# Will this change to a Trainium2 kernel pass its check?

The kernel runs 3 model parts in a row (fnetl, yuan, dsdec) on the 8 cores of one Trainium2 chip. It is written with Tile and Bass and kept as a source tree under src/, which a build step joins into one file. The check builds it, runs it in the instruction-level simulator with the race detector on, and compares the outputs with a reference. The source before the change passes.

## The change

~~~diff
--- a/src/common/order.py
+++ b/src/common/order.py
@@ -18,4 +18,10 @@
 def run(job):
     for _ in job:
         pass
+def together(*jobs):
+    jobs = list(jobs)
+    while jobs:
+        for job in list(jobs):
+            if next(job, None) is None:
+                jobs.remove(job)
 
--- a/src/common/setup.py
+++ b/src/common/setup.py
@@ -21,7 +21,7 @@
     k.ident = k.sb["ident"]
     consts.identity(k.nc, k.ident[:])
     for name in ("thin0", "thin1"):
-        k.nc.vector.memset(k.sb["land." + name][:], 0.0)
+        k.nc.gpsimd.memset(k.sb["land." + name][:], 0.0)
 def run(k):
     nc = k.nc
     nc.gpsimd.memset(k.sb["zeros"][:], 0.0)
--- a/src/common/stream.py
+++ b/src/common/stream.py
@@ -1,6 +1,23 @@
 from dataclasses import dataclass
 RING = 24
 DMA = 16
+PIECE = 512
+def pieces(dst, src):
+    n = dst.shape[-1]
+    cuts = -(-n // PIECE)
+    cols = [slice(c * n // cuts, (c + 1) * n // cuts) for c in range(cuts)]
+    return [(dst[(slice(None),) * (len(dst.shape) - 1) + (c,)], src[(slice(None),) * (len(src.shape) - 1) + (c,)]) for c in cols]
+def tiles(ap):
+    return ap.rearrange("(k p) n -> p k n", p=128)
+def down_parts(t, w, half):
+    out = []
+    for u in range(2):
+        full = w[u * half : u * half + 256, :].rearrange("(b p) n -> p b n", p=128)
+        out += pieces(t[:, u, :2, :], full) + pieces(t[: half - 256, u, 2, :], w[u * half + 256 : (u + 1) * half, :])
+    return out
+def gate_up_parts(t, gate, up, half, u):
+    cols = slice(u * half, (u + 1) * half)
+    return [(t[:, :, i, :], tiles(w[:, cols])) for i, w in enumerate((gate, up))]
 @dataclass
 class Load:
     buf: str
--- a/src/common/thin_mlp.py
+++ b/src/common/thin_mlp.py
@@ -2,9 +2,9 @@
 from src.common.types import ACT, ALU, GROUP, GROUPS, P
 def blocks(half):
     return [(b, min(P, half - b)) for b in range(0, half, P)]
-def gate_up(k, xT, w, half, bank):
+def gate_up(k, xT, w, bank):
     ps = k.ps.take(bank)
-    thin.project(k, ps, xT, lambda kt: [w[:, kt, g // 2, (g % 2) * half : (g % 2 + 1) * half] for g in range(GROUPS)])
+    thin.project(k, ps, xT, lambda kt: [w[g % 2][:, kt, g // 2, :] for g in range(GROUPS)])
     return ps
 def hidden(k, ps, half, rstd, s, hid):
     low, high = slice(0, 64), slice(64, P)
--- a/src/common/vectors.py
+++ b/src/common/vectors.py
@@ -1,6 +1,7 @@
 from dataclasses import dataclass
 from src.common.arena import Buf
 from src.common.steps import STEP
+from src.common.stream import Load
 from src.common.types import BF16, F32, GROUP, P
 @dataclass
 class Row:
@@ -26,32 +27,37 @@
     return [
         Buf("vrow", (P, 1024), BF16, 0, STEP["norm1"]),
         Buf("vsel", (P, 5, P), BF16, 0, STEP["norm1"]),
-        Buf("vecs", (TOTAL, P), BF16, 0, STEP["dft"]),
+        Buf("vecs", (TOTAL - OWN[1], P), BF16, 0, STEP["norm1"]),
+        Buf("vown", (OWN[1], P), BF16, 0, STEP["norm1"]),
         Buf("cols", (P, TOTAL), F32, 0, end),
     ]
-def load(k):
-    nc, vrow, vecs = k.nc, k.sb["vrow"], k.sb["vecs"]
-    at = 0
-    for name, n in COLUMNS:
-        src, dst = k.ins[name][:].flatten(), vecs[at : at + n, :]
-        if name.startswith("dsdec"):
-            dst, src = dst.rearrange("k (c p) -> k c p", p=32), src.partition_broadcast(4).unsqueeze(0)
-        else:
-            src = src.rearrange("(k p) -> k p", p=P)
-        nc.scalar.dma_start(out=dst, in_=src)
-        at += n
-    for r in ROWS:
-        src = k.ins[r.name][:].flatten().rearrange("(k c) -> k c", c=r.cols)
-        nc.scalar.dma_start(out=vrow[r.row : r.row + r.rows, r.at : r.at + r.cols], in_=src)
+def loads():
+    def as_columns(t, ins):
+        out, at = [], 0
+        for name, n in COLUMNS:
+            src, dst = ins[name][:].flatten(), t[at : at + n, :]
+            if name.startswith("dsdec"):
+                dst, src = dst.rearrange("k (c p) -> k c p", p=32), src.partition_broadcast(4).unsqueeze(0)
+            else:
+                src = src.rearrange("(k p) -> k p", p=P)
+            out.append((dst, src))
+            at += n
+        return out
+    def as_rows(t, ins):
+        views = [(r, ins[r.name][:].flatten().rearrange("(k c) -> k c", c=r.cols)) for r in ROWS]
+        return [(t[r.row : r.row + r.rows, r.at : r.at + r.cols], src) for r, src in views]
+    return [Load("vecs", as_columns, 0), Load("vrow", as_rows, 0)]
 def load_own(k):
     name, n = OWN
     pid = k.nc.scalar.partition_id()
     src = k.ins[name][:].rearrange("(k p) -> k p", p=P)
-    k.nc.scalar.dma_start(out=k.sb["vecs"][TOTAL - n : TOTAL, :], in_=src[k.bass.ds(pid * n, n), :])
+    k.nc.scalar.dma_start(out=k.sb["vown"][:, :], in_=src[k.bass.ds(pid * n, n), :])
 def columns(k):
     nc, cols = k.nc, k.sb["cols"]
-    ps = k.ps.flip((0, 1))
-    nc.tensor.transpose(ps[:, :TOTAL], k.sb["vecs"][:, :], k.ident[:TOTAL, :TOTAL])
+    ps, n = k.ps.flip((0, 1)), OWN[1]
+    first = TOTAL - n
+    nc.tensor.transpose(ps[:, :first], k.sb["vecs"][:, :], k.ident[:first, :first])
+    nc.tensor.transpose(ps[:, first:TOTAL], k.sb["vown"][:, :], k.ident[:n, :n])
     nc.vector.tensor_copy(cols[:], ps[:, :TOTAL])
     k.cols, at = {}, 0
     for name, n in COLUMNS:
--- a/src/dsdec/finish.py
+++ b/src/dsdec/finish.py
@@ -35,7 +35,7 @@
     return rstd
 def mlp(k, rstd, banks):
     sb = k.sb
-    ps = thin_mlp.gate_up(k, sb["d.xT"], sb["d.wgu"], HALF, banks[0])
+    ps = thin_mlp.gate_up(k, sb["d.xT"], (sb["d.wgu0"], sb["d.wgu1"]), banks[0])
     thin_mlp.hidden(k, ps, HALF, rstd, sb["d.s"], sb["d.hid"])
     thin_mlp.turn_hidden(k, sb["d.hid"], sb["d.hidT"], HALF, banks[1])
     ps = thin_mlp.down(k, sb["d.hidT"], sb["d.wd"], HALF, banks[2])
--- a/src/dsdec/plan.py
+++ b/src/dsdec/plan.py
@@ -1,8 +1,7 @@
 from src.common.arena import Buf
 from src.common.steps import STEP
-from src.common.stream import Load
+from src.common.stream import Load, down_parts, gate_up_parts, pieces, tiles
 from src.common.types import BF16, CORES, F32, P
-from src.yuan.plan import down_parts, tiles
 from src.dsdec.config import CC, HALF, HEADS, KV, LAT, PAD, ROT, ROW, S, SEQS, SI
 BLOCKS = 3
 ROWS = SEQS * PAD
@@ -27,8 +26,9 @@
         b("uv", (P, CC, HEADS * P), BF16, "sum", "mix"),
         b("turner", (P, P), BF16, "norm1", "query"),
         b("wo", (P, HEADS, 2048), BF16, "query", "mix"),
-        b("wgu", (P, 16, 2, 2 * HALF), BF16, "last", "end"),
-        b("wd", (P, 2, BLOCKS, 2048), BF16, "gate", "end"),
+        b("wgu0", (P, 16, 2, HALF), BF16, "mix", "end"),
+        b("wgu1", (P, 16, 2, HALF), BF16, "mix", "end"),
+        b("wd", (P, 2, BLOCKS, 2048), BF16, "mix", "end"),
         b("ga", (P, 512), BF16, "start", "query"),
         b("gm", (P, 512), BF16, "start", "gate"),
         b("gc", (SEQS, LAT), BF16, "start", "attend"),
@@ -73,11 +73,11 @@
     def cache(b, step):
         for name in ("lat", "rot"):
             past = f"dsdec_{name}_past"
-            load(f"{name}{b}", lambda t, ins, past=past: [(t[:], ins[past][b].rearrange("(p i) c -> p i c", p=P))], step)
+            load(f"{name}{b}", lambda t, ins, past=past: [(t[:], tiles(ins[past][b]))], step)
     def heads(name):
         return lambda t, ins: [(t[:], ins["dsdec_" + name][:, :, :].rearrange("(k p) h e -> p k (h e)", p=P))]
     def whole(name):
-        return lambda t, ins: [(t[:], tiles(ins["dsdec_" + name][:, :]))]
+        return lambda t, ins: pieces(t[:], tiles(ins["dsdec_" + name][:, :]))
     load("uk", heads("w_uk"), "att")
     load("wq", whole("w_q"), "att")
     cache(0, "o")
@@ -86,7 +86,8 @@
     load("uv", heads("w_uv"), "sum")
     cache(2, "query")
     load("wo", whole("w_o"), "query")
-    load("wd", lambda t, ins: down_parts(t, ins["dsdec_w_down"], HALF), "gate")
-    load("wgu", lambda t, ins: [(t[:, :, i, :], tiles(ins["dsdec_" + n][:, :])) for i, n in enumerate(("w_gate", "w_up"))], "last")
+    for u in range(2):
+        load(f"wgu{u}", lambda t, ins, u=u: gate_up_parts(t, ins["dsdec_w_gate"], ins["dsdec_w_up"], HALF, u), "mix")
+    load("wd", lambda t, ins: down_parts(t, ins["dsdec_w_down"], HALF), "mix")
     return out
 
--- a/src/fnetl/dft.py
+++ b/src/fnetl/dft.py
@@ -18,10 +18,7 @@
             nc.tensor.transpose(ps[:, t * ROWS : (t + 1) * ROWS], rows[:, i, t * P : (t + 1) * P], k.ident[:ROWS, :ROWS])
         out = tT[:, :, i * ROWS : (i + 1) * ROWS]
         view = ps[:, : TI * ROWS].rearrange("p (t r) -> p t r", t=TI)
-        if i == 0:
-            nc.vector.tensor_copy(out, view)
-        else:
-            nc.scalar.mul(out, view, -1.0)
+        nc.vector.tensor_scalar_mul(out, view, 1.0 - 2.0 * i)
 def positions(k):
     nc, tT, aT = k.nc, k.sb["f.tT"], k.sb["f.aT"]
     ps = [k.ps.take(b, cols=4 * P) for b in range(2, 6)]
--- a/src/fnetl/norm1.py
+++ b/src/fnetl/norm1.py
@@ -13,7 +13,6 @@
         copy(k.sb["f.src1"][:, i], view[:, :, base : base + HALF])
     for par in BASE:
         send(k, par)
-    residual(k, mean, rstd)
 def turned(k):
     xhat = k.sb["f.xhat"]
     ps = k.ps.flip((0,))
@@ -37,8 +36,9 @@
             nc.vector.tensor_scalar_mul(w[:, d, :], w[:, d, :], gain[:, d : d + 1])
 def send(k, par):
     k.ex.gather(k.sb["f.x1T." + par][:], k.sb["f.src1"][:, list(BASE).index(par)], "R p k t -> S p R k t")
-def residual(k, mean, rstd):
-    v, res = k.sb["f.v"], k.sb["f.res"]
+def residual(k):
+    v, res, small = k.sb["f.v"], k.sb["f.res"], k.sb["f.small"]
+    mean, rstd = small[:ROWS, 0:1], small[:ROWS, 2:3]
     norms.centered_gain(k.nc, res[:], v[:], mean, k.sb["f.gain1"][:])
     norms.scaled_bias(k.nc, res[:], res[:], rstd, k.sb["f.bias"][:])
 
--- a/src/fnetl/plan.py
+++ b/src/fnetl/plan.py
@@ -1,6 +1,7 @@
+from src.common import vectors
 from src.common.arena import Buf
 from src.common.steps import STEP
-from src.common.stream import Load
+from src.common.stream import Load, pieces, tiles
 from src.common.types import BF16, F32, P
 from src.fnetl.config import BASE, DK, HALF, HK, ROWS, T, TI, TILES, TOKENS
 X1 = {"odd": "land.bulk0", "even": "land.thin0"}
@@ -56,12 +57,11 @@
     load("rows", own_tables)
     for i in range(TI):
         load(f"x{i}", lambda t, ins, i=i: [(t[:], ins["fnetl_x"][i * P : (i + 1) * P, :])])
+    out.extend(vectors.loads())
     for i in range(DK // 2):
         for buf, table in (("cosd", "fnetl_cos_d"), ("sind", "fnetl_sin_d")):
             load(f"{buf}{i}", lambda t, ins, i=i, table=table: [(t[:], tiles(ins[table][2 * i * P : 2 * (i + 1) * P, :]))])
-    load("wup", lambda t, ins: [(t[:], tiles(ins["fnetl_w_m0up"][:, :]))])
-    load("wdn", lambda t, ins: [(t[:], tiles(ins["fnetl_w_m0down"][:, :]))])
+    load("wup", lambda t, ins: pieces(t[:], tiles(ins["fnetl_w_m0up"][:, :])))
+    load("wdn", lambda t, ins: pieces(t[:], tiles(ins["fnetl_w_m0down"][:, :])))
     return out
-def tiles(ap):
-    return ap.rearrange("(k p) n -> p k n", p=P)
 
--- a/src/schedule.py
+++ b/src/schedule.py
@@ -1,7 +1,9 @@
+import itertools
 from concourse import bass
 from src.common import exchange, order, setup, vectors
 from src.common.kit import Kit
 from src.common.steps import STEP
+from src.common.types import ACT
 from src.dsdec import attend as dsdec_attend
 from src.dsdec import cache, finish, newtoken, query
 from src.dsdec import plan as dsdec_plan
@@ -27,63 +29,66 @@
             yuan(k)
             dsdec(k)
 def begin(k):
-    vectors.load(k)
+    dft.tables(k)
     dft.own_rows(k)
     vectors.load_own(k)
     setup.run(k)
-    dft.tables(k)
     dft.positions(k)
+def fnet(k):
+    norm1.run(k, dft.features(k))
+    k.stream.pump(STEP["norm1"])
     vectors.columns(k)
-def fnet(k):
-    mixed = dft.features(k)
+    norm1.fold(k, 2)
     vectors.run(k)
-    norm1.fold(k, 2)
-    norm1.run(k, mixed)
-    k.stream.pump(STEP["norm1"])
+    norm1.residual(k)
     prepare.masks(k)
     prepare.swap(k)
     cache.pads(k)
     cache.rotation(k)
-    prepare.tables(k, 1)
-    prepare.fold(k)
-    order.run(mlp.up(k, "odd", (0, 1, 2, 3)))
-    k.stream.pump(STEP["down"])
-    order.run(mlp.down(k, "odd", (0, 1, 2, 3)))
+    k.warm(3)
+    fold = prepare.fold(k)
+    order.together(mlp.up(k, "odd", (0, 1, 2, 3)), itertools.islice(fold, 4))
+    order.together(mlp.down(k, "odd", (0, 1, 2, 3)), itertools.islice(fold, 3))
+    order.run(fold)
+    k.stream.pump(STEP["norm2"])
     order.run(mlp.up(k, "even", FILL))
-    parts = norm2.sums(k, "odd", (0, 1))
-    norm2.run(k, "odd", parts)
+    norm2.run(k, "odd", norm2.sums(k, "odd", (0, 1)))
     k.filler.add("down.even", mlp.down(k, "even", FILL))
     k.filler.fill(3.5)
     handover.send(k, (2, 3))
     k.filler.finish("down.even")
-    k.warm(3)
+    prepare.tables(k, 0)
+    k.warm(5)
 def yuan(k):
     qkv.run(k)
     k.stream.pump(STEP["att"])
     attend.last_scores(k, 0)
     scored = attend.bulk_scores(k, (4, 5))
-    k.filler.add("norm2.even", norm2.even(k, (6, 7)))
     attend.last_mix(k, (1, 2))
     thin_path.project(k, 3)
     attend.bulk_softmax(k, scored)
+    k.nc.scalar.preload_act_table(ACT.Silu)
     k.stream.pump(STEP["o"])
     order.run(attend.bulk_mix(k, scored, (6, 7, 4, 5)))
-    k.filler.finish("norm2.even")
-    order.run(bulk_o.project(k, FILL))
-    norm2.store(k, "odd")
+    k.filler.add("norm2.even", norm2.even(k, (6, 7)))
+    k.filler.add("o.bulk", bulk_o.project(k, FILL))
+    k.filler.fill(5)
     x2 = thin_path.attended(k, 0)
-    thin_path.mlp(k, x2, (1, 2, 3))
+    thin_path.norm(k, x2, (1, 2))
+    k.filler.finish("o.bulk")
+    thin_path.mlp(k, (1, 2, 3))
     k.stream.pump(STEP["sum"])
-    order.run(bulk_o.attended(k, (4, 5, 6)))
     order.run(cache.turn_up_keys(k, FILL))
     order.run(cache.turn_cache(k, 0, FILL))
+    order.run(bulk_o.attended(k, (4, 5, 6)))
     order.run(cache.turn_cache(k, 1, FILL))
 def dsdec(k):
     thin_path.finish(k, 0)
     query.run(k, (0, 1, 2, 3))
     k.stream.pump(STEP["query"])
+    norm2.store(k, "odd")
+    order.run(bulk_mlp.token_norms(k, (4, 5)))
     order.run(cache.turn_cache(k, 2, FILL))
-    order.run(bulk_mlp.token_norms(k, (4, 5)))
     k.filler.add("gate_up", bulk_mlp.gate_up(k, FILL))
     newtoken.run(k, 3)
     dsdec_attend.queries(k, 0)
@@ -92,18 +97,19 @@
     k.filler.fill(3)
     dsdec_attend.flip(k, (0, 3))
     dsdec_attend.mix(k, total, 1)
+    k.stream.pump(STEP["mix"])
     k.filler.fill(3)
     finish.mixed(k, (0, 2, 3))
     finish.project(k, 1)
+    k.filler.fill(7)
+    rstd = finish.attended(k, (0, 1, 2))
     k.filler.finish("gate_up")
-    k.stream.pump(STEP["gate"])
-    k.stream.pump(STEP["last"])
     norm2.output(k)
     thin_path.store(k)
-    rstd = finish.attended(k, (0, 1, 2))
     k.filler.add("down", bulk_mlp.down(k, FILL))
+    k.filler.fill(6)
+    finish.mlp(k, rstd, (0, 1, 3))
     k.filler.finish("down")
-    finish.mlp(k, rstd, (0, 1, 3))
+    finish.output(k, 0)
     order.run(bulk_mlp.output(k, (4, 5, 6, 7)))
-    finish.output(k, 0)
 
--- a/src/yuan/bulk_mlp.py
+++ b/src/yuan/bulk_mlp.py
@@ -22,14 +22,13 @@
     nc.vector.tensor_copy(r2[:], ps[:, :])
     yield 0.8
 def gate_up(k, banks):
-    nc, w, x, r2, gs, hb = (k.nc, *(k.sb["y." + s] for s in ("wgu", "xall", "r2", "gs", "hb")))
+    nc, x, r2, gs, hb = (k.nc, *(k.sb["y." + s] for s in ("xall", "r2", "gs", "hb")))
     for i, (u, b, at, n) in enumerate(PARTS):
-        col = u * HALF + at
-        both = []
+        w, both = k.sb[f"y.wgu{u}"], []
         for which in range(2):
             ps = k.ps.next(banks, cols=BULK)
             for kt in range(16):
-                nc.tensor.matmul(ps[:n, :], w[:, kt, which, col : col + n], x[:, kt // 2, kt % 2, :], start=kt == 0, stop=kt == 15)
+                nc.tensor.matmul(ps[:n, :], w[:, kt, which, at : at + n], x[:, kt // 2, kt % 2, :], start=kt == 0, stop=kt == 15)
                 if kt == 7:
                     yield 1.1
             scaled = gs[:n, i % 2, which, :]
--- a/src/yuan/plan.py
+++ b/src/yuan/plan.py
@@ -1,6 +1,6 @@
 from src.common.arena import Buf
 from src.common.steps import STEP
-from src.common.stream import Load
+from src.common.stream import Load, down_parts, gate_up_parts, pieces, tiles
 from src.common.types import BF16, CORES, F32, P
 from src.yuan.config import BULK, DK, HALF, HEADS, SLOT, T, TILES
 BLOCKS = 3
@@ -9,10 +9,10 @@
         return Buf("y." + name, shape, dtype, STEP[born], STEP[dies], landing, on)
     return [
         b("w3", (P, DK, 3, 256), BF16, "norm1", "qkv"),
-        b("whigh", (P, DK, 3, 256), BF16, "norm1", "norm1"),
-        b("tmp", (P, 2, 768), F32, "norm1", "norm1"),
-        b("cs", (P, 3, 2, P), BF16, "norm1", "norm1"),
-        b("csT", (P, 2, T), F32, "norm1", "qkv"),
+        b("whigh", (P, DK, 3, 256), BF16, "norm1", "down"),
+        b("tmp", (P, 2, 768), F32, "up", "down"),
+        b("cs", (P, 3, 2, P), BF16, "norm1", "over"),
+        b("csT", (P, 2, T), F32, "over", "qkv"),
         b("swap", (P, P), BF16, "norm1", "qkv"),
         b("rope", (P, 3, T), F32, "qkv", "o"),
         b("plain", (P, 2, T), BF16, "qkv", "qkv"),
@@ -27,10 +27,11 @@
         b("pn", (P, 5, T), BF16, "att", "o"),
         b("pT", (P, 2, 4 * P), BF16, "att", "o"),
         b("stat", (P, 16), F32, "att", "o"),
-        b("mixT", (P, HEADS, T), BF16, "att", "o"),
-        b("wo", (P, HEADS, 2048), BF16, "norm1", "o"),
-        b("wgu", (P, 2 * DK, 2, 2 * HALF), BF16, "norm1", "gate"),
-        b("wd", (P, 2, BLOCKS, 2048), BF16, "down", "last"),
+        b("mixT", (P, HEADS, T), BF16, "att", "mlp"),
+        b("wo", (P, HEADS, 2048), BF16, "norm1", "mlp"),
+        b("wgu0", (P, 2 * DK, 2, HALF), BF16, "norm1", "gate"),
+        b("wgu1", (P, 2 * DK, 2, HALF), BF16, "norm1", "gate"),
+        b("wd", (P, 2, BLOCKS, 2048), BF16, "norm2", "last"),
         b("gm", (P, 512), BF16, "start", "mlp"),
         b("part1", (P, 512), BF16, "o", "o"),
         b("recv1", (P, CORES, 512), BF16, "start", "mlp", on="land.thin0"),
@@ -77,16 +78,9 @@
     load("w3", qkv(0))
     load("whigh", qkv(1))
     load("cs", rotary)
-    load("wo", lambda t, ins: [(t[:], tiles(ins["yuan_w_o"][:, :]))])
-    load("wgu", lambda t, ins: [(t[:, :, i, :], tiles(ins["yuan_" + n][:, :])) for i, n in enumerate(("w_gate", "w_up"))])
-    load("wd", lambda t, ins: down_parts(t, ins["yuan_w_down"], HALF), "down")
-    return out
-def tiles(ap):
-    return ap.rearrange("(k p) n -> p k n", p=P)
-def down_parts(t, w, half):
-    out = []
+    load("wo", lambda t, ins: pieces(t[:], tiles(ins["yuan_w_o"][:, :])))
     for u in range(2):
-        full = w[u * half : u * half + 2 * P, :].rearrange("(b p) n -> p b n", p=P)
-        out += [(t[:, u, :2, :], full), (t[: half - 2 * P, u, 2, :], w[u * half + 2 * P : (u + 1) * half, :])]
+        load(f"wgu{u}", lambda t, ins, u=u: gate_up_parts(t, ins["yuan_w_gate"], ins["yuan_w_up"], HALF, u))
+    load("wd", lambda t, ins: down_parts(t, ins["yuan_w_down"], HALF), "norm2")
     return out
 
--- a/src/yuan/prepare.py
+++ b/src/yuan/prepare.py
@@ -6,6 +6,7 @@
         low, part = flat(w3[:, d]), tmp[:, d % 2, :]
         nc.scalar.mul(part, low, gain[:, d : d + 1])
         nc.vector.scalar_tensor_tensor(low, flat(high[:, d]), gain[:, DK + d : DK + d + 1], part, op0=ALU.mult, op1=ALU.add)
+        yield 0
 def flat(ap):
     return ap.rearrange("p m n -> p (m n)")
 def tables(k, bank):
--- a/src/yuan/thin_path.py
+++ b/src/yuan/thin_path.py
@@ -20,14 +20,16 @@
             tokens = source[:, 7, d * 40 + 8 : (d + 1) * 40]
             k.nc.tensor.matmul(thin.group(ps, j)[:, b * P : (b + 1) * P], tokens, k.ident[:], start=False, stop=b == thin.BLOCKS - 1)
     return ps
-def mlp(k, x2, banks):
+def norm(k, x2, banks):
     sb, nc = k.sb, k.nc
+    nc.vector.tensor_tensor(sb["y.xg"][:], x2[:, :], sb["y.gm"][:], op=ALU.mult)
     thin.square_sum(k, x2[:, :], sb["y.junk"][:], sb["y.small"])
-    nc.vector.tensor_tensor(sb["y.xg"][:], x2[:, :], sb["y.gm"][:], op=ALU.mult)
     thin.turn(k, sb["y.xg"], sb["y.xT"], banks[0])
-    rstd = thin.rms(k, sb["y.small"], banks[1], EPS)
+    thin.rms(k, sb["y.small"], banks[1], EPS)
     nc.vector.tensor_copy(sb["y.x2"][:], x2[:, :])
-    ps = thin_mlp.gate_up(k, sb["y.xT"], sb["y.wgu"], HALF, banks[2])
+def mlp(k, banks):
+    sb, rstd = k.sb, k.sb["y.small"][:, 1:2]
+    ps = thin_mlp.gate_up(k, sb["y.xT"], (sb["y.wgu0"], sb["y.wgu1"]), banks[2])
     thin_mlp.hidden(k, ps, HALF, rstd, sb["y.s"], sb["y.hid"])
     thin_mlp.turn_hidden(k, sb["y.hid"], sb["y.hidT"], HALF, banks[0])
     ps = thin_mlp.down(k, sb["y.hidT"], sb["y.wd"], HALF, banks[1])
~~~

## Review

The diff moves lifetimes in src/yuan/plan.py: y.cs now runs norm1 to over, y.csT over to qkv, y.tmp up to down. Which tiles does the whole Yuan plan hold, with which steps, and in what order are its loads queued?

~~~text
$ cat -n src/yuan/plan.py | sed -n '1,80p'
1	from src.common.arena import Buf
2	from src.common.steps import STEP
3	from src.common.stream import Load
4	from src.common.types import BF16, CORES, F32, P
5	from src.yuan.config import BULK, DK, HALF, HEADS, SLOT, T, TILES
6	BLOCKS = 3
7	def bufs():
8	    def b(name, shape, dtype, born, dies, landing=False, on=""):
9	        return Buf("y." + name, shape, dtype, STEP[born], STEP[dies], landing, on)
10	    return [
11	        b("w3", (P, DK, 3, 256), BF16, "norm1", "qkv"),
12	        b("whigh", (P, DK, 3, 256), BF16, "norm1", "norm1"),
13	        b("tmp", (P, 2, 768), F32, "norm1", "norm1"),
14	        b("cs", (P, 3, 2, P), BF16, "norm1", "norm1"),
15	        b("csT", (P, 2, T), F32, "norm1", "qkv"),
16	        b("swap", (P, P), BF16, "norm1", "qkv"),
17	        b("rope", (P, 3, T), F32, "qkv", "o"),
18	        b("plain", (P, 2, T), BF16, "qkv", "qkv"),
19	        b("turned", (P, 2, 2, T), F32, "qkv", "qkv"),
20	        b("in", (P, CORES, SLOT // 2), F32, "start", "mlp", True),
21	        b("vin", (P, DK, T), BF16, "qkv", "qkv"),
22	        b("qT", (P, HEADS, T), BF16, "qkv", "o"),
23	        b("kT", (P, HEADS, T), BF16, "qkv", "o"),
24	        b("v", (P, 3, HEADS * P), BF16, "qkv", "o"),
25	        b("mask", (P, P + 64), BF16, "norm1", "o"),
26	        b("p", (P, 2, T), F32, "att", "o"),
27	        b("pn", (P, 5, T), BF16, "att", "o"),
28	        b("pT", (P, 2, 4 * P), BF16, "att", "o"),
29	        b("stat", (P, 16), F32, "att", "o"),
30	        b("mixT", (P, HEADS, T), BF16, "att", "o"),
31	        b("wo", (P, HEADS, 2048), BF16, "norm1", "o"),
32	        b("wgu", (P, 2 * DK, 2, 2 * HALF), BF16, "norm1", "gate"),
33	        b("wd", (P, 2, BLOCKS, 2048), BF16, "down", "last"),
34	        b("gm", (P, 512), BF16, "start", "mlp"),
35	        b("part1", (P, 512), BF16, "o", "o"),
36	        b("recv1", (P, CORES, 512), BF16, "start", "mlp", on="land.thin0"),
37	        b("x2", (P, 512), F32, "mlp", "query"),
38	        b("xg", (P, 512), BF16, "mlp", "mlp"),
39	        b("xT", (P, 4, P), BF16, "mlp", "mlp"),
40	        b("junk", (P, 512), BF16, "mlp", "mlp"),
41	        b("small", (P, 8), F32, "mlp", "mlp"),
42	        b("s", (P, HALF), BF16, "mlp", "mlp"),
43	        b("hid", (P, HALF), BF16, "mlp", "mlp"),
44	        b("hidT", (P, BLOCKS, 64), BF16, "mlp", "mlp"),
45	        b("part2", (P, 512), BF16, "mlp", "sum"),
46	        b("recv2", (P, CORES, 512), BF16, "start", "query", on="land.thin1"),
47	        b("resT", (P, 2, T), BF16, "qkv", "sum"),
48	        b("partb", (P, 16, BULK), BF16, "o", "sum"),
49	        b("partd", (P, 16, BULK), BF16, "last", "end"),
50	        b("recvb", (P, CORES, 2, BULK), BF16, "start", "sum", on="land.bulk1"),
51	        b("x2T", (P, 2, BULK), F32, "sum", "end"),
52	        b("x2g", (P, 2, BULK), BF16, "sum", "query"),
53	        b("sq", (P, 2, BULK), BF16, "sum", "sum"),
54	        b("ssrow", (1, BULK), F32, "sum", "query"),
55	        b("ss", (CORES, BULK), F32, "start", "attend", True),
56	        b("xall", (P, CORES, 2, BULK), BF16, "start", "gate", on="land.bulk0"),
57	        b("tok", (P, 4), F32, "attend", "attend"),
58	        b("diag", (P, 3, P), F32, "attend", "attend"),
59	        b("r2", (P, BULK), F32, "attend", "gate"),
60	        b("gs", (P, 2, 2, BULK), BF16, "attend", "gate"),
61	        b("hb", (P, 2 * BLOCKS, BULK), BF16, "attend", "last"),
62	        b("recvd", (P, CORES, 2, BULK), BF16, "start", "end", on="land.bulk1"),
63	        b("y1T", (P, 2, BULK), BF16, "end", "end"),
64	        b("rows", (P, 3, 256), BF16, "end", "end"),
65	    ]
66	def loads():
67	    out = []
68	    def load(buf, parts, step="norm1"):
69	        out.append(Load("y." + buf, parts, STEP[step]))
70	    def qkv(half):
71	        rows = slice(half * DK * P, (half + 1) * DK * P)
72	        return lambda t, ins: [(t[:, :, i, :], tiles(ins["yuan_" + n][rows, :])) for i, n in enumerate(("w_q", "w_k", "w_v"))]
73	    def rotary(t, ins):
74	        tables = [(i, ins["yuan_" + n]) for i, n in enumerate(("cos", "sin"))]
75	        full = [(t[:, :2, i, :64], table[: 2 * P, :].rearrange("(t p) f -> p t f", p=P)) for i, table in tables]
76	        return full + [(t[: T - 2 * P, 2, i, :64], table[2 * P :, :]) for i, table in tables]
77	    load("w3", qkv(0))
78	    load("whigh", qkv(1))
79	    load("cs", rotary)
80	    load("wo", lambda t, ins: [(t[:], tiles(ins["yuan_w_o"][:, :]))])
~~~

The diff states every lifetime through Buf of src/common/arena.py, imported in each plan. How does the arena place tiles, and what separates two tiles that share bytes when one dies at the step where the other is born?

~~~text
$ cat -n src/common/arena.py | sed -n '1,80p'
1	import math
2	from dataclasses import dataclass
3	from concourse import mybir
4	SBUF_BYTES = 212_800
5	ALIGN = 64
6	@dataclass
7	class Buf:
8	    name: str
9	    shape: tuple
10	    dtype: object
11	    born: int
12	    dies: int
13	    landing: bool = False
14	    on: str = ""
15	    offset: int = -1
16	    @property
17	    def bytes(self):
18	        n = mybir.dt.size(self.dtype)
19	        for d in self.shape[1:]:
20	            n *= d
21	        return -(-n // ALIGN) * ALIGN
22	def fit(bufs):
23	    placed = []
24	    for b in bufs:
25	        rivals = sorted((o for o in placed if o.born <= b.dies and b.born <= o.dies), key=lambda o: o.offset)
26	        at = 0
27	        for o in rivals:
28	            if at + b.bytes <= o.offset:
29	                break
30	            at = max(at, o.offset + o.bytes)
31	        b.offset = at
32	        placed.append(b)
33	    return max(b.offset + b.bytes for b in placed)
34	def place(bufs):
35	    own = [b for b in bufs if not b.on]
36	    size = [math.sqrt(b.bytes) * (b.dies - b.born + 2) for b in own]
37	    best, seed = SBUF_BYTES + 1, 1
38	    for attempt in range(400):
39	        keys = []
40	        for s in size:
41	            seed = seed * 1103515245 + 12345 & 0x7FFFFFFF
42	            keys.append(s * (1 + attempt / 200 * (seed / 0x7FFFFFFF - 0.5)))
43	        used = fit([b for _, b in sorted(zip(keys, own), key=lambda x: (-x[0], x[1].name))])
44	        if used <= SBUF_BYTES:
45	            return {b.name: b for b in bufs}
46	        best = min(best, used)
47	    raise AssertionError(f"the buffers do not fit: {best} bytes at best")
48	class Arena:
49	    def __init__(self, pool, bufs):
50	        self.pool, self.plan, self.live = pool, place(bufs), {}
51	    def open(self, name):
52	        if name not in self.live:
53	            b = self.plan[name]
54	            self.live[name] = self.view(b) if b.on else self.pool.tile(list(b.shape), b.dtype, name=name, tag=name, offset=b.offset)
55	        return self.live[name]
56	    def view(self, b):
57	        base, n = self.open(b.on), 1
58	        for d in b.shape[1:]:
59	            n *= d
60	        flat = base[: b.shape[0], :n]
61	        names = [f"d{i}" for i in range(1, len(b.shape))]
62	        sizes = dict(zip(names[1:], b.shape[2:]))
63	        return flat.rearrange(f"p ({' '.join(names)}) -> p {' '.join(names)}", **sizes)
64	    __getitem__ = open
65	    def landings(self):
66	        return [self.open(b.name)[:] for b in self.plan.values() if b.landing]
~~~

The diff names STEP from src/common/steps.py in each plan and in each pump call of src/schedule.py. In which order do the steps stand, and do over, up, down, norm2, mix and last exist?

~~~text
$ cat -n src/common/steps.py | sed -n '1,20p'
1	ORDER = "start dft norm1 up down norm2 over qkv att o mlp sum query attend mix gate last end".split()
2	STEP = {name: i for i, name in enumerate(ORDER)}
~~~

The arena keeps two tiles apart when their step ranges overlap inclusively; a view on a landing tile is not placed at all. The steps exist, over standing after norm2. For the fnetl hunk: which lifetimes and landing views does src/fnetl/plan.py give, f.small, f.v, f.res, f.bias included?

~~~text
$ cat -n src/fnetl/plan.py | sed -n '1,68p'
1	from src.common.arena import Buf
2	from src.common.steps import STEP
3	from src.common.stream import Load
4	from src.common.types import BF16, F32, P
5	from src.fnetl.config import BASE, DK, HALF, HK, ROWS, T, TI, TILES, TOKENS
6	X1 = {"odd": "land.bulk0", "even": "land.thin0"}
7	X2 = {"odd": "land.bulk1", "even": "land.bulk0"}
8	def bufs():
9	    def b(name, shape, dtype, born, dies, on=""):
10	        return Buf("f." + name, shape, dtype, STEP[born], STEP[dies], on=on)
11	    out = [
12	        b("rows", (ROWS, 2, T), BF16, "start", "dft"),
13	        *(b(f"x{i}", (P, 1024), BF16, "start", "dft") for i in range(TI)),
14	        b("xres", (ROWS, 1024), BF16, "start", "norm1"),
15	        b("tT", (P, TI, 2 * ROWS), BF16, "start", "dft"),
16	        b("aT", (P, DK, 2 * ROWS), BF16, "dft", "dft"),
17	        *(b(f"{n}{i}", (P, 2, 1024), BF16, "start", "dft") for n in ("cosd", "sind") for i in range(DK // 2)),
18	        b("gain1", (ROWS, 1024), BF16, "start", "norm1"),
19	        b("affine2", (ROWS, 2, 1024), BF16, "start", "o"),
20	        b("bias", (ROWS, 1024), F32, "start", "norm1"),
21	        b("wup", (P, DK, 512), BF16, "start", "down"),
22	        b("wdn", (P, HK, 1024), BF16, "start", "norm2"),
23	        b("v", (ROWS, 1024), F32, "norm1", "norm1"),
24	        b("xhat", (ROWS, 1024), BF16, "norm1", "norm1"),
25	        b("res", (ROWS, 1024), F32, "norm1", "o"),
26	        b("src1", (P, 2, DK, HALF), BF16, "norm1", "down"),
27	        b("small", (P, 64), F32, "norm1", "o"),
28	        b("bup", (P, HK), F32, "dft", "down"),
29	        b("shift", (P, DK), BF16, "dft", "norm1"),
30	        b("v2", (ROWS, 1024), F32, "norm2", "o"),
31	        b("y", (ROWS, 1024), BF16, "norm2", "o"),
32	        b("over", (P, 200), F32, "norm2", "over"),
33	        b("diag", (HALF, HALF), F32, "norm2", "over"),
34	    ]
35	    for par in BASE:
36	        out += [
37	            b("x1T." + par, (P, 8, DK, HALF), BF16, "start", "down", on=X1[par]),
38	            b("hT." + par, (P, HK, TOKENS), BF16, "up", "norm2"),
39	            b("part." + par, (P, len(TILES), 1024), BF16, "down", "over"),
40	            b("recv." + par, (P, len(TILES), 1024), BF16, "start", "over", on=X2[par]),
41	        ]
42	    return out
43	def rows_of(ap, parity):
44	    return ap.rearrange("(r two) d -> two r d", two=2)[parity]
45	def loads():
46	    out = []
47	    def load(buf, parts):
48	        out.append(Load("f." + buf, parts, STEP["start"]))
49	    def own_tables(t, ins):
50	        tables = enumerate((ins["fnetl_cos_t"], ins["fnetl_sin_t"]))
51	        return [
52	            (t[base : base + HALF, i, :], rows_of(table[:, :], 1 if par == "odd" else 0))
53	            for i, table in tables
54	            for par, base in BASE.items()
55	        ]
56	    load("rows", own_tables)
57	    for i in range(TI):
58	        load(f"x{i}", lambda t, ins, i=i: [(t[:], ins["fnetl_x"][i * P : (i + 1) * P, :])])
59	    for i in range(DK // 2):
60	        for buf, table in (("cosd", "fnetl_cos_d"), ("sind", "fnetl_sin_d")):
61	            load(f"{buf}{i}", lambda t, ins, i=i, table=table: [(t[:], tiles(ins[table][2 * i * P : 2 * (i + 1) * P, :]))])
62	    load("wup", lambda t, ins: [(t[:], tiles(ins["fnetl_w_m0up"][:, :]))])
63	    load("wdn", lambda t, ins: [(t[:], tiles(ins["fnetl_w_m0down"][:, :]))])
64	    return out
65	def tiles(ap):
66	    return ap.rearrange("(k p) n -> p k n", p=P)
~~~

The diff moves many calls of src/schedule.py. What was the old order, so that each use can be set against the step of its tile's birth and death?

~~~text
$ cat -n src/schedule.py | sed -n '1,80p'
1	from concourse import bass
2	from src.common import exchange, order, setup, vectors
3	from src.common.kit import Kit
4	from src.common.steps import STEP
5	from src.dsdec import attend as dsdec_attend
6	from src.dsdec import cache, finish, newtoken, query
7	from src.dsdec import plan as dsdec_plan
8	from src.fnetl import dft, handover, mlp, norm1, norm2
9	from src.fnetl import plan as fnetl_plan
10	from src.yuan import attend, bulk_mlp, bulk_o, prepare, qkv, thin_path
11	from src.yuan import plan as yuan_plan
12	FILL = (4, 5, 6, 7)
13	def run(tc, ins, outs):
14	    bufs = setup.bufs() + vectors.bufs() + fnetl_plan.bufs() + yuan_plan.bufs() + dsdec_plan.bufs()
15	    loads = fnetl_plan.loads() + yuan_plan.loads() + dsdec_plan.loads()
16	    with tc.sbuf_pool(name="arena", bufs=1) as sbuf, tc.psum_pool(name="banks", bufs=1) as psum:
17	        k = Kit(tc, ins, outs, sbuf, psum, bufs, loads)
18	        k.bass, k.filler = bass, order.Filler()
19	        k.out_landings = {**norm2.landings(k.nc), **bulk_mlp.landings(k.nc)}
20	        landings = k.sb.landings() + [t[:, :, :] for t in k.out_landings.values()]
21	        dft.pads(k)
22	        k.stream.pump(STEP["start"])
23	        setup.clear(k)
24	        with exchange.opened(tc, landings) as k.ex, tc.manual_schedule():
25	            begin(k)
26	            fnet(k)
27	            yuan(k)
28	            dsdec(k)
29	def begin(k):
30	    vectors.load(k)
31	    dft.own_rows(k)
32	    vectors.load_own(k)
33	    setup.run(k)
34	    dft.tables(k)
35	    dft.positions(k)
36	    vectors.columns(k)
37	def fnet(k):
38	    mixed = dft.features(k)
39	    vectors.run(k)
40	    norm1.fold(k, 2)
41	    norm1.run(k, mixed)
42	    k.stream.pump(STEP["norm1"])
43	    prepare.masks(k)
44	    prepare.swap(k)
45	    cache.pads(k)
46	    cache.rotation(k)
47	    prepare.tables(k, 1)
48	    prepare.fold(k)
49	    order.run(mlp.up(k, "odd", (0, 1, 2, 3)))
50	    k.stream.pump(STEP["down"])
51	    order.run(mlp.down(k, "odd", (0, 1, 2, 3)))
52	    order.run(mlp.up(k, "even", FILL))
53	    parts = norm2.sums(k, "odd", (0, 1))
54	    norm2.run(k, "odd", parts)
55	    k.filler.add("down.even", mlp.down(k, "even", FILL))
56	    k.filler.fill(3.5)
57	    handover.send(k, (2, 3))
58	    k.filler.finish("down.even")
59	    k.warm(3)
60	def yuan(k):
61	    qkv.run(k)
62	    k.stream.pump(STEP["att"])
63	    attend.last_scores(k, 0)
64	    scored = attend.bulk_scores(k, (4, 5))
65	    k.filler.add("norm2.even", norm2.even(k, (6, 7)))
66	    attend.last_mix(k, (1, 2))
67	    thin_path.project(k, 3)
68	    attend.bulk_softmax(k, scored)
69	    k.stream.pump(STEP["o"])
70	    order.run(attend.bulk_mix(k, scored, (6, 7, 4, 5)))
71	    k.filler.finish("norm2.even")
72	    order.run(bulk_o.project(k, FILL))
73	    norm2.store(k, "odd")
74	    x2 = thin_path.attended(k, 0)
75	    thin_path.mlp(k, x2, (1, 2, 3))
76	    k.stream.pump(STEP["sum"])
77	    order.run(bulk_o.attended(k, (4, 5, 6)))
78	    order.run(cache.turn_up_keys(k, FILL))
79	    order.run(cache.turn_cache(k, 0, FILL))
80	    order.run(cache.turn_cache(k, 1, FILL))
~~~

The diff adds pieces and part lists to src/common/stream.py, and RING and DMA stand beside them. How does pump issue loads, on which queues and in which order, and what does it wait for?

~~~text
$ cat -n src/common/stream.py | sed -n '1,80p'
1	from dataclasses import dataclass
2	RING = 24
3	DMA = 16
4	@dataclass
5	class Load:
6	    buf: str
7	    parts: object
8	    step: int
9	class Stream:
10	    def __init__(self, kit, loads):
11	        self.kit, self.loads, self.turn = kit, list(loads), 0
12	        self.ring = [kit.tc.alloc_semaphore(f"stream{i}") for i in range(RING)]
13	    def pump(self, step):
14	        kit, batch = self.kit, []
15	        while self.loads and self.loads[0].step <= step:
16	            batch.append(self.loads.pop(0))
17	        while batch:
18	            now, batch = batch[:RING], batch[RING:]
19	            done = {}
20	            with kit.tc.tile_critical(name=f"stream_{self.turn}", done=done):
21	                for load in now:
22	                    sem = self.ring[self.turn % RING]
23	                    self.turn += 1
24	                    tile = kit.sb[load.buf]
25	                    parts = load.parts(tile, kit.ins)
26	                    for dst, src in parts:
27	                        kit.nc.sync.dma_start(out=dst, in_=src).then_inc(sem, DMA)
28	                    done[(sem, DMA * len(parts))] = [tile]
~~~

pump issues loads in list order on sync. The diff pumps norm2, opening y.wd (born norm2), before mlp.up even, while f.wup, f.bup and f.x1T die at down. It also queues norm2.even later, behind bulk_mix, and moves norm2.store odd past pump query. Hazards: y.wd over f.wup; mlp tiles over f.v2, f.y or f.res. Which tiles does src/fnetl/norm2.py read where?

~~~text
$ cat -n src/fnetl/norm2.py | sed -n '1,80p'
1	from src.common import norms
2	from src.common.types import BF16
3	from src.fnetl.config import BASE, D, EPS, HALF, TILES
4	def own(par):
5	    return slice(BASE[par], BASE[par] + HALF)
6	def sums(k, par, banks):
7	    recv, out = k.sb["f.recv." + par], []
8	    for h, bank in enumerate(banks):
9	        ps = k.ps.take(bank)
10	        for j, (_, n) in enumerate(TILES):
11	            rhs = recv[: 8 * n, j, h * 512 : (h + 1) * 512]
12	            k.nc.tensor.matmul(ps[own(par), :], k.select[: 8 * n, j, :], rhs, start=j == 0, stop=j == len(TILES) - 1)
13	        out.append(ps[own(par), :])
14	    return out
15	def run(k, par, parts):
16	    nc, rows = k.nc, own(par)
17	    v, y, res, small, affine = (k.sb["f." + n] for n in ("v2", "y", "res", "small", "affine2"))
18	    mean, rstd = norms.added_stats(k, v[rows, :], parts, res[rows, :], small[rows, 16:32], EPS)
19	    norms.centered_gain(nc, v[rows, :], v[rows, :], mean, affine[rows, 0, :])
20	    norms.scaled_bias(nc, y[rows, :], v[rows, :], rstd, affine[rows, 1, :])
21	def landings(nc):
22	    return {par: nc.dram_tensor("f_out_" + par, [8, HALF, D], BF16) for par in BASE}
23	def store(k, par):
24	    k.ex.gather(k.out_landings[par][:, :, :], k.sb["f.y"][own(par), :], "R q d -> S R q d")
25	def output(k):
26	    rows = k.outs[0][:, :].rearrange("(r q two) d -> two r q d", q=HALF, two=2)
27	    for par in BASE:
28	        k.nc.sync.dma_start(out=rows[1 if par == "odd" else 0], in_=k.out_landings[par][:, :, :])
29	def even(k, banks):
30	    run(k, "even", sums(k, "even", banks))
31	    yield 1.4
32	    store(k, "even")
33	    yield 0.1
~~~

The arena passes an explicit offset to pool.tile and never releases. What do the documents say of tiles whose bytes overlap, of the wait a new tile gets, and of reads of the old one afterwards?

~~~text
$ grep -rnE 'offset=|overlap|tile_critical|manual_schedule|[Rr]eleas' docs
(library or docs, not printed)
~~~

The early pump of y.wd matters for tiles ending at down. Which lines in src read or open f.wup, f.bup, f.x1T, f.hT, f.part and f.src1, and which lines read y.tmp, y.cs, y.csT, y.whigh, y.small and y.mixT?

~~~text
$ grep -rnE '"f\.(wup|wdn|bup|x1T\.|hT\.|part\.|src1|recv\.|v|shift|bias|gain1)"|"y\.(tmp|cs|csT|whigh|small|mixT|w3)"|sb\["cols|k\.cols|"y\." \+' src
src/common/vectors.py:52:    nc, cols = k.nc, k.sb["cols"]
src/common/vectors.py:56:    k.cols, at = {}, 0
src/common/vectors.py:58:        k.cols[name] = cols[:, at : at + n]
src/common/vectors.py:60:    k.cols[OWN[0] + " own"] = cols[:, at : at + OWN[1]]
src/common/vectors.py:62:        upper = k.cols["dsdec_sin"][half * 64 + 32 : half * 64 + 64, :]
src/common/vectors.py:84:        for i, out in enumerate((k.sb["f.gain1"][:, cols], affine[:, 0, cols], affine[:, 1, cols])):
src/common/vectors.py:86:        spread(k, k.sb["f.bias"][:, cols], [(five, 1), (five, 2)], cols, 4 + h)
src/fnetl/norm1.py:5:    nc, v, xhat = k.nc, k.sb["f.v"], k.sb["f.xhat"]
src/fnetl/norm1.py:13:        copy(k.sb["f.src1"][:, i], view[:, :, base : base + HALF])
src/fnetl/norm1.py:24:    nc, w, gain = k.nc, k.sb["f.wup"], k.cols["fnetl_g_a0"]
src/fnetl/norm1.py:25:    bias = k.sb["f.bup"]
src/fnetl/norm1.py:26:    shift = k.sb["f.shift"]
src/fnetl/norm1.py:27:    nc.vector.tensor_copy(shift[:], k.cols["fnetl_b_a0"])
src/fnetl/norm1.py:32:    nc.vector.tensor_tensor(bias[:], ps[:, :], k.cols["fnetl_b_m0up"], op=ALU.add)
src/fnetl/norm1.py:39:    k.ex.gather(k.sb["f.x1T." + par][:], k.sb["f.src1"][:, list(BASE).index(par)], "R p k t -> S p R k t")
src/fnetl/norm1.py:41:    v, res = k.sb["f.v"], k.sb["f.res"]
src/fnetl/norm1.py:42:    norms.centered_gain(k.nc, res[:], v[:], mean, k.sb["f.gain1"][:])
src/fnetl/norm1.py:43:    norms.scaled_bias(k.nc, res[:], res[:], rstd, k.sb["f.bias"][:])
src/fnetl/norm2.py:7:    recv, out = k.sb["f.recv." + par], []
src/fnetl/mlp.py:10:    nc, x1T, hT, w = k.nc, k.sb["f.x1T." + par], k.sb["f.hT." + par], k.sb["f.wup"]
src/fnetl/mlp.py:15:        bias = k.sb["f.bup"][:, m : m + 1]
src/fnetl/mlp.py:20:    nc, hT, w = k.nc, k.sb["f.hT." + par], k.sb["f.wdn"]
src/fnetl/mlp.py:21:    part, recv = k.sb["f.part." + par], k.sb["f.recv." + par]
src/dsdec/cache.py:25:    cos, sin = k.cols["dsdec_cos"], k.cols["dsdec_sin"]
src/yuan/bulk_mlp.py:25:    nc, w, x, r2, gs, hb = (k.nc, *(k.sb["y." + s] for s in ("wgu", "xall", "r2", "gs", "hb")))
src/yuan/thin_path.py:6:    mixT, wo = k.sb["y.mixT"], k.sb["y.wo"]
src/yuan/thin_path.py:25:    thin.square_sum(k, x2[:, :], sb["y.junk"][:], sb["y.small"])
src/yuan/thin_path.py:28:    rstd = thin.rms(k, sb["y.small"], banks[1], EPS)
src/yuan/plan.py:9:        return Buf("y." + name, shape, dtype, STEP[born], STEP[dies], landing, on)
src/yuan/plan.py:69:        out.append(Load("y." + buf, parts, STEP[step]))
src/yuan/prepare.py:4:    nc, w3, high, tmp, gain = k.nc, k.sb["y.w3"], k.sb["y.whigh"], k.sb["y.tmp"], k.cols["yuan_g_a"]
src/yuan/prepare.py:12:    nc, cs, csT = k.nc, k.sb["y.cs"], k.sb["y.csT"]
src/yuan/attend.py:38:    k.nc.vector.tensor_copy(k.sb["y.mixT"][:, :, at : at + n], out[:, :].rearrange("p (h t) -> p h t", h=HEADS))
src/yuan/attend.py:74:        k.evac(k.sb["y.mixT"][:, :, at : at + P], out[:, :].rearrange("p (h t) -> p h t", h=HEADS))
src/yuan/qkv.py:10:    csT, rope = k.sb["y.csT"], k.sb["y.rope"]
src/yuan/qkv.py:16:    w3 = k.sb["y.w3"]
src/yuan/qkv.py:31:    w3, vin, v = k.sb["y.w3"], k.sb["y.vin"], k.sb["y.v"]
src/yuan/bulk_o.py:4:    nc, mixT, wo, part = k.nc, k.sb["y.mixT"], k.sb["y.wo"], k.sb["y.partb"]
src/yuan/bulk_o.py:24:        gain = k.cols["yuan_g_m own"][:, m : m + 1]
~~~

The hit in docs/trainium-docs/programming-models/02-tile.md lines 48 to 54 says hand-placed tiles may overlap and Tile waits on the first write. If y.wd covers f.wup and mlp.up even reads f.wup afterwards, what happens: a wait, a refusal, a cycle, or a stale read?

~~~text
$ cat -n docs/trainium-docs/programming-models/02-tile.md | sed -n '44,112p'
(library or docs, not printed)
~~~

The grep over src showed src/fnetl/mlp.py line 10 reads f.wup and f.x1T, line 15 f.bup; norm2 reads v2, y, res, all ending at o. Which other tiles with which steps does dsdec add that could take the place of y.wd?

~~~text
$ grep -rnE '^[A-Z_, ]+ = |Buf\("|^        \*?\(?b\("|b\(f"' src
src/schedule.py:12:FILL = (4, 5, 6, 7)
src/common/arena.py:4:SBUF_BYTES = 212_800
src/common/arena.py:5:ALIGN = 64
src/common/stream.py:2:RING = 24
src/common/stream.py:3:DMA = 16
src/common/setup.py:6:LANDINGS = {"thin0": 4096, "thin1": 4096, "bulk0": 4736, "bulk1": 4736}
src/common/setup.py:10:        Buf("ident", (P, P), BF16, 0, end),
src/common/setup.py:11:        Buf("select", (P, len(TILES), HALF), BF16, 0, STEP["over"]),
src/common/setup.py:12:        Buf("zeros", (P, 512), BF16, 0, end),
src/common/setup.py:13:        Buf("minus_half", (P, 1), F32, 0, end),
src/common/setup.py:14:        Buf("ones", (P, P), F32, 0, end),
src/common/setup.py:16:        Buf("one_bf", (P, 1), BF16, 0, end),
src/common/setup.py:17:        Buf("same_token", (P, P), F32, 0, end),
src/common/setup.py:18:        Buf("mean_of", (CORES, P), F32, 0, end),
src/common/steps.py:1:ORDER = "start dft norm1 up down norm2 over qkv att o mlp sum query attend mix gate last end".split()
src/common/steps.py:2:STEP = {name: i for i, name in enumerate(ORDER)}
src/common/vectors.py:12:ROWS = [
src/common/vectors.py:21:COLUMNS = [("fnetl_g_a0", 8), ("fnetl_b_a0", 8), ("fnetl_b_m0up", 4), ("yuan_g_a", 16), ("dsdec_cos", 1), ("dsdec_sin", 1)]
src/common/vectors.py:22:OWN = ("yuan_g_m", 2)
src/common/vectors.py:23:TOTAL = sum(n for _, n in COLUMNS) + OWN[1]
src/common/vectors.py:27:        Buf("vrow", (P, 1024), BF16, 0, STEP["norm1"]),
src/common/vectors.py:28:        Buf("vsel", (P, 5, P), BF16, 0, STEP["norm1"]),
src/common/vectors.py:29:        Buf("vecs", (TOTAL, P), BF16, 0, STEP["dft"]),
src/common/vectors.py:30:        Buf("cols", (P, TOTAL), F32, 0, end),
src/common/thin.py:3:BLOCKS = 4
src/common/thin.py:4:KT = GROUPS * BLOCKS
src/common/thin.py:5:FIRST = 8
src/common/exchange.py:3:SEMS = 40
src/common/types.py:4:ACT = mybir.ActivationFunctionType
src/common/types.py:5:ALU = mybir.AluOpType
src/common/types.py:6:AXIS_X = mybir.AxisListType.X
src/common/types.py:7:CORES = 8
src/common/types.py:8:ALL = [list(range(CORES))]
src/common/types.py:9:SPLIT = ("core_a", "core_b", "hbm")
src/common/types.py:10:P = 128
src/common/types.py:11:BANK = 2048
src/common/types.py:12:THIN = 24
src/common/types.py:13:GROUPS = 4
src/common/types.py:14:GROUP = 32
src/common/norms.py:2:STATS = 6
(217 lines in all)
~~~

02-tile.md lines 48 and 62 say a first write waits for the last use of the earlier tile on its bytes, and that the compile ends in a deadlock message where one instruction reads a tile and writes another tile on those bytes. The config grep did not show the dsdec tiles. Under manual_schedule, does a y.wd load traced ahead of the f.wup readers wait, or close a cycle?

~~~text
$ grep -rnE 'manual_schedule|[Dd]eadlock|last use|traced order|traced earlier|traced later' docs/trainium-docs/programming-models/02-tile.md
(library or docs, not printed)
~~~

02-tile.md lines 184 and 206 say the written order stands, Tile adds the data waits, and the compile stops where the slot that one instruction waits for is freed only by another written after it on the same engine. y.wd over f.wup is then likely a wait. The late reader of f.y stays open, since no line read places its bytes. Does the check bear this out?

## Verdict

1. The change alters lifetimes in src/yuan/plan.py, splits y.wgu, and moves pumps, fold, tables, norm2.even and norm2.store. fit in src/common/arena.py line 25 separates tiles whose step ranges meet, ends included.
2. y.csT (over to qkv) may lie on f.hT (up to norm2). prepare.tables now follows filler.finish("down.even"), so it is traced after the f.hT readers. y.cs lasts to over. y.tmp and y.whigh end at down, and the last of fold runs before pump norm2. Both f.hT and f.part meet step down, so neither shares their bytes.
3. y.wd (born norm2) is pumped before mlp.up even, which reads f.wup and f.bup, both ending at down. Bytes may be shared. Tile makes the first write wait for the last use; the load is on sync (stream.py line 27), and that batch holds y.wd alone. No line read shows those readers needing a later sync instruction, so likely a delay.
4. vecs and vown now last to norm1, and vectors.columns precedes the up tiles. residual reads f.v, f.gain1 and f.bias before y.tmp is written.
5. Open and weighing most: f.y ends at o, but norm2.store odd now follows pump query. A tile born at mlp on its bytes could close a cycle through the gather's engine. Neither placement nor engine was read; likely it does not.
6. Also open: the columns of y.small and f.small, the dsdec lifetimes, the filler order and the new cache row order, all likely consistent.

Forecast: passes.

## The check

~~~text
tile_stack_fnetl_yuan_dsdec.py: 38 modules, 1631 lines
Relative error of output 0 in the simulator: 2.918e-03
Relative error of output 1 in the simulator: 5.871e-03
Relative error of output 2 in the simulator: 6.561e-03
1 passed
~~~

## What the pass rests on

The check passed, so the open f.y and y.wd points did not fire; that does not show why. The diff stretches y.cs from norm1 to over since prepare.tables moved to the end of fnet. Which engines read y.cs and write y.csT and y.tmp in src/yuan/prepare.py?

~~~text
$ cat -n src/yuan/prepare.py | sed -n '1,40p'
1	from src.common.types import ALU, P
2	from src.yuan.config import DK, MASKED, T, TILES
3	def fold(k):
4	    nc, w3, high, tmp, gain = k.nc, k.sb["y.w3"], k.sb["y.whigh"], k.sb["y.tmp"], k.cols["yuan_g_a"]
5	    for d in range(DK):
6	        low, part = flat(w3[:, d]), tmp[:, d % 2, :]
7	        nc.scalar.mul(part, low, gain[:, d : d + 1])
8	        nc.vector.scalar_tensor_tensor(low, flat(high[:, d]), gain[:, DK + d : DK + d + 1], part, op0=ALU.mult, op1=ALU.add)
9	        yield 0
10	def flat(ap):
11	    return ap.rearrange("p m n -> p (m n)")
12	def tables(k, bank):
13	    nc, cs, csT = k.nc, k.sb["y.cs"], k.sb["y.csT"]
14	    for tile, n in ((slice(0, 2), P), (slice(2, 3), T - 2 * P)):
15	        nc.gpsimd.tensor_copy(cs[:n, tile, :, 64:], cs[:n, tile, :, :64])
16	    ps = k.ps.flip((bank,))
17	    for i in range(2):
18	        for tile, (at, n) in enumerate(TILES):
19	            nc.tensor.transpose(ps[:, i * T + at : i * T + at + n], cs[:n, tile, i, :], k.ident[:n, :n])
20	    for i in range(2):
21	        nc.vector.tensor_copy(csT[:, i, :], ps[:, i * T : (i + 1) * T])
22	def masks(k):
23	    nc, mask = k.nc, k.sb["y.mask"]
24	    nc.gpsimd.memset(mask[:], 0.0)
25	    for rows, cols in ((slice(0, P), slice(0, P)), (slice(0, 64), slice(P, P + 64)), (slice(64, P), slice(P, P + 64))):
26	        view = mask[rows, cols]
27	        nc.gpsimd.affine_select(
28	            out=view, in_=view, pattern=[[-1, view.shape[1]]], compare_op=ALU.is_ge, fill=MASKED, base=0, channel_multiplier=1
29	        )
30	def swap(k):
31	    nc, sw = k.nc, k.sb["y.swap"]
32	    nc.vector.tensor_scalar_mul(sw[:, :64], k.ident[:, 64:], -1.0)
33	    nc.vector.tensor_copy(sw[:, 64:], k.ident[:, :64])
~~~

src/fnetl/mlp.py opens f.hT at lines 10 and 20, as the grep showed. Which engine writes f.hT there, between the load of y.cs and its reader in prepare.tables?

~~~text
$ cat -n src/fnetl/mlp.py | sed -n '1,45p'
1	from src.common.types import ACT, P
2	from src.fnetl.config import BLOCK, DK, HALF, HK, TILES, TOKENS
3	def by_core(ap):
4	    view = ap.rearrange("p (r q) -> p r q", q=HALF)
5	    return view[:, :, :32].rearrange("p r (j q) -> p r j q", q=BLOCK), view[:, :, 32:]
6	def by_tile(ap):
7	    full = ap[:, : 16 * BLOCK].rearrange("p (j r q) -> p r j q", r=8, q=BLOCK)
8	    return full, ap[:, 16 * BLOCK :].rearrange("p (r q) -> p r q", r=8)
9	def up(k, par, banks):
10	    nc, x1T, hT, w = k.nc, k.sb["f.x1T." + par], k.sb["f.hT." + par], k.sb["f.wup"]
11	    for m in range(HK):
12	        ps = k.ps.next(banks)
13	        for d in range(DK):
14	            nc.tensor.matmul(ps[:, :TOKENS], w[:, d, m * P : (m + 1) * P], x1T[:, :, d, :], start=d == 0, stop=d == DK - 1)
15	        bias = k.sb["f.bup"][:, m : m + 1]
16	        for out, in_ in zip(by_tile(hT[:, m, :]), by_core(ps[:, :TOKENS])):
17	            nc.scalar.activation(out, in_, ACT.Gelu_apprx_tanh, bias=bias)
18	        yield 1.1
19	def down(k, par, banks):
20	    nc, hT, w = k.nc, k.sb["f.hT." + par], k.sb["f.wdn"]
21	    part, recv = k.sb["f.part." + par], k.sb["f.recv." + par]
22	    for j, (first, n) in enumerate(TILES):
23	        rows = 8 * n
24	        for h in range(2):
25	            ps = k.ps.next(banks)
26	            for m in range(HK):
27	                lhsT = hT[:, m, 8 * first : 8 * first + rows]
28	                nc.tensor.matmul(ps[:rows, :], lhsT, w[:, m, h * 512 : (h + 1) * 512], start=m == 0, stop=m == HK - 1)
29	            k.evac(part[:rows, j, h * 512 : (h + 1) * 512], ps[:rows, :])
30	        k.ex.scatter(recv[:rows, j, :], part[:rows, j, :], "R (S q) n -> S (R q) n")
31	        yield 1.8
~~~

In prepare.py, lines 7 and 8, each fold step writes y.tmp on scalar and reads y.whigh on vector; tables at line 15 writes y.cs on gpsimd, and mlp.py line 17 writes f.hT on scalar. Does a y.whigh lifetime ending at norm1, before fold at up and down, still leave a kernel that can be ordered?

The death of y.whigh at down keeps fit (src/common/arena.py line 25) from giving its bytes to y.tmp, f.hT or f.part, which are born at up or down. Fold reads y.whigh in all DK steps, the first 4 now beside mlp.up, the next 3 beside mlp.down and the rest after it. If it ends at norm1, y.tmp or f.hT likely shares its bytes. The first scalar write of that tile then waits for the last vector read of y.whigh, which itself needs y.tmp filled by later scalar instructions: a cycle that Tile should refuse at the build.

~~~diff
--- a/src/yuan/plan.py
+++ b/src/yuan/plan.py
@@ -9,7 +9,7 @@
         return Buf("y." + name, shape, dtype, STEP[born], STEP[dies], landing, on)
     return [
         b("w3", (P, DK, 3, 256), BF16, "norm1", "qkv"),
-        b("whigh", (P, DK, 3, 256), BF16, "norm1", "down"),
+        b("whigh", (P, DK, 3, 256), BF16, "norm1", "norm1"),
         b("tmp", (P, 2, 768), F32, "up", "down"),
         b("cs", (P, 3, 2, P), BF16, "norm1", "over"),
         b("csT", (P, 2, T), F32, "over", "qkv"),
~~~

A deadlock from Tile's scheduler at the build is likely, with a text on tile slots or releases around y.whigh and y.tmp or f.hT. The simulator should not start.

~~~text
tile_stack_fnetl_yuan_dsdec.py: 38 modules, 1631 lines
E   concourse.bass_interp.DeadlockException: Deadlock detected!
E   Tile y.tmp_545 (needed by I-546, InstActivation from src/yuan/prepare.py:7) is waiting for a slot of tag 'y.tmp' (without tag= or offset=, a tile's tag is its name) of pool 'arena' (bufs=1); live tiles on the bytes of that tag's free slots: y.whigh_365.
E   If tiles on the same bytes must be live at the same time, give one of them other bytes, for example with offset= or a larger ring window.
Core 0 deadlocked waiting for tile slot y.tmp_545 (space=SB, bytes=786432, tag=Some("y.tmp_arena_95")) in I-546
(cores stuck: [0]; every core's waits and its program are in check.log)
1 failed
~~~

## Why

The changed kernel passed. In src/yuan/plan.py y.whigh lives from norm1 to down and y.tmp from up to down; the ranges meet, so fit in src/common/arena.py (line 25) gives them separate bytes. In src/yuan/prepare.py each fold step fills y.tmp on scalar (line 7), then reads it with y.whigh on vector (line 8). With y.whigh ending at norm1, the build stopped: y.tmp waited for bytes that y.whigh held, while reads of y.whigh needed y.tmp filled. That run isolates this lifetime alone; why the later norm2.store odd and the y.wd load, pumped before mlp.up even, do no harm is not isolated. In these runs y.whigh and y.tmp, used together in each fold step, passed where their step ranges met and deadlocked in Tile's scheduler where y.whigh's range ended before y.tmp's began.

Read before the verdict: src/yuan/plan.py:1-80, src/common/arena.py:1-80, src/common/steps.py:1-20, src/fnetl/plan.py:1-68, src/schedule.py:1-80, src/common/stream.py:1-80, src/fnetl/norm2.py:1-80, docs/trainium-docs/programming-models/02-tile.md:44-112.
